# Will this change to a Trainium2 kernel pass its check?

The kernel runs 3 model parts in a row (gemma, jetmoe, whisper) on the 8 cores of one Trainium2 chip. It is written with Tile and Bass and kept as a source tree under src/, which a build step joins into one file. The check builds it, runs it in the instruction-level simulator with the race detector on, and compares the outputs with a reference. The source before the change passes.

## The change

~~~diff
--- a/src/common/plan.py
+++ b/src/common/plan.py
@@ -31,8 +31,10 @@
 }
 DENSE = {"w": (110592, 24576), "hid": (143232, 11264), "x": (188416, 19712)}
 WHISPER = {
-    "remote": (0, 32768),
-    "first": (32768, 57344),
+    "remote": (24576, 32768),
+    "first": (57344, 16384),
+    "second": (0, 24576),
+    "third": (73728, 16384),
     "memT": (90112, 15360),
     "late": (106496, 28672),
     "early": (135168, 8064),
@@ -46,7 +48,7 @@
     "gain": (2, 3), "y": (2, 3), "row_y": 1, "row_x": 1, "sum_y": 0, "sum_x": 6, "x1T": 0, "r2": 6,
     "w_gate": (4, 2), "w_up": (5, 3),
     "w_gate_piped": (0, 2, 4), "w_up_piped": (1, 3, 5),
-    "y2": (6, 5), "row_z": (0, 0, 0, 1), "sum_z": (7, 2, 7, 0),
+    "part": (6, 1, 5), "y2": (2, 2, 2, 7), "row_z": 0, "sum_z": (7, 7, 7, 0),
 }
 DOWN_BANKS = ((0, 3), (3, 3), (6, 3), (9, 3), (12, 2), (14, 2))
 CUT_BANKS = ({"vector": 0, "scalar": 1}, {"vector": 2, "scalar": 3}, {"vector": 4}, {"scalar": 5})
@@ -64,10 +66,11 @@
 }
 KV_BANKS = [2, 3, 4]
 KV_BANKS_BESIDE_SCORES = [6, 7]
-check_apart([JETMOE[r] for r in ("ws", "early", "late")], [GEMMA[r] for r in ("hid0", "h2", "wo")])
-check_apart([WHISPER[r] for r in ("first", "memT", "early")], [JETMOE[r] for r in ("recv", "ws", "keep")])
+FIRST = ("first", "second", "third")
+check_apart([JETMOE[r] for r in ("ws", "early", "late")], [GEMMA[r] for r in ("hid0", "h2", "hid3", "wo")])
+check_apart([WHISPER[r] for r in (*FIRST, "memT", "early")], [JETMOE[r] for r in ("recv", "ws", "keep")])
 check_apart([JETMOE[r] for r in ("mine0", "mine2")], [*DENSE.values(), *(WHISPER[r] for r in WHISPER)])
-check_apart([WHISPER[r] for r in ("remote", "first", "memT", "early")], DENSE.values())
+check_apart([WHISPER[r] for r in ("remote", *FIRST, "memT", "early")], DENSE.values())
 check_apart([JETMOE["x"], JETMOE["next"]], [*DENSE.values(), *(WHISPER[r] for r in WHISPER if r != "x")])
 assert GEMMA_Y == JETMOE["x"] and JETMOE["next"] == WHISPER["x"]
 
--- a/src/gemma/config.py
+++ b/src/gemma/config.py
@@ -8,6 +8,7 @@
 FF = 9216
 FC = FF // N_CORES
 NG = 3
+NF = 9
 EPS = 1e-6
 ROOT_D = 1.0 / 48.0
 CAP = 50.0
@@ -15,7 +16,8 @@
 BIG = 3.0e38
 def input_shard_spec():
     return {
-        **cut("w_q w_k w_v w_o w_gate w_up w_down", None, EIGHT),
+        **cut("w_q w_k w_v w_o w_gate w_up", None, EIGHT),
+        **cut("w_down", EIGHT, None),
         **cut("g_a2 g_m g_m2", EIGHT),
     }
 
--- a/src/gemma/loads.py
+++ b/src/gemma/loads.py
@@ -1,7 +1,7 @@
 import concourse.bass as bass
 from src.common.base import N_CORES, P
 from src.common.stream import in_steps, row, runs, tiles_of, whole
-from src.gemma.config import COLS, KD, NT
+from src.gemma.config import COLS, D, KD, NT
 from src.gemma.plan import gate_up_columns
 def rest(k, which):
     w, pieces = k.w_rest[which], []
@@ -43,13 +43,11 @@
         loads.append(main_rows(k, name, w, slice(384 * g, 384 * (g + 1)), 8))
     k.stream.load(f"ld_gu{g}", loads, after=after)
 def load_down(k, places):
-    rows = k.ins["w_down"].rearrange("(n i p) c -> n p i c", p=P, i=2)
-    loads = []
+    rows, loads = tiles_of(k.ins["w_down"]), []
     for region, count in places:
         for _ in range(count):
-            n = len(k.w_down) // 2
-            w = k.tile(region, f"w_down{n}", [P, 2, COLS])
-            k.w_down += [w[:, 0, :], w[:, 1, :]]
-            loads.append(whole(w, rows[n]))
+            n = len(k.w_down)
+            k.w_down.append(k.tile(region, f"w_down{n}", [P, D]))
+            loads.append(whole(k.w_down[n], rows[:, n, :]))
     k.stream.load(f"ld_down{len(k.w_down)}", loads)
 
--- a/src/gemma/mlp.py
+++ b/src/gemma/mlp.py
@@ -1,6 +1,7 @@
 from src.common.base import ACTF, ALU, N_CORES, P, SP, ts
-from src.common.matmul import accumulate, accumulate_in_parts
-from src.gemma.config import COLS, D, KD, NG
+from src.common.evacuate import copy
+from src.common.matmul import accumulate
+from src.gemma.config import COLS, D, KD, NF
 from src.gemma.norm import add_residual, scale, weigh
 def operands(k, name, g, t, j):
     f = P * (3 * g + j)
@@ -19,12 +20,11 @@
     nc.vector.tensor_tensor(out=gate[:], in0=ps["w_gate"][:], in1=r2, op=ALU.mult)
     nc.scalar.activation(out=gelu[:], in_=gate[:], func=ACTF.Gelu_apprx_tanh)
     nc.vector.tensor_tensor(out=up[:], in0=ps["w_up"][:], in1=r2, op=ALU.mult)
-    h = k.hid_mine[n % len(k.hid_mine)]
-    nc.vector.tensor_tensor(out=h[:], in0=gelu[:], in1=up[:], op=ALU.mult)
+    nc.vector.tensor_tensor(out=k.hid[t, g][:], in0=gelu[:], in1=up[:], op=ALU.mult)
 def gate_up_pipeline(k, g, t, n):
     nc, names = k.nc, ("w_gate", "w_up")
     ps = {name: k.bank(name + "_piped", [P, 3, P], turn=n) for name in names}
-    gate, gelu, up, h = k.gate, k.gelu[n % 2], k.up[n % 2], k.hid_mine[n % len(k.hid_mine)]
+    gate, gelu, up, h = k.gate, k.gelu[n % 2], k.up[n % 2], k.hid[t, g]
     pe, dve, act = range(3)
     read = [*(k.w_all[name, g] for name in names), *k.w_rest.values(), k.h_main[t], k.h_rest[t]]
     r2 = k.r2[:, t : t + 1, :].to_broadcast([P, 3, P])
@@ -44,16 +44,22 @@
         s.wait(nc.vector, activated, s.mark(scaled_up, dve, [ps["w_up"], k.r2]))
         hidden = nc.vector.tensor_tensor(out=h[:], in0=gelu[:], in1=up[:], op=ALU.mult)
         s.mark(hidden, dve, [gelu, up, h])
-def send_hidden(k, g, t, n):
-    k.ex_hid.gather(k.hid[t, g][:], k.hid_mine[n % len(k.hid_mine)][:])
-ORDER = [(g, r, j) for g in range(NG) for r in range(N_CORES) for j in range(3)]
-LAST_GROUP = (NG - 1) * N_CORES * 3
-SHARE_BEHIND, FINISH_BEHIND = 8, 60
-CUTS = ((LAST_GROUP,), (LAST_GROUP, LAST_GROUP + SHARE_BEHIND), (SHARE_BEHIND,), (SHARE_BEHIND, FINISH_BEHIND))
+FINISH_BEHIND, SUM_BEHIND, SHARE_BEHIND = 3, 5, 6
 def down(k, t):
+    part = k.y_part[t % 2]
+    for owner in range(N_CORES):
+        if owner in (FINISH_BEHIND, SUM_BEHIND, SHARE_BEHIND):
+            yield
+        ps = k.bank("part", [P, COLS], turn=N_CORES * t + owner)
+        cols = ts(owner, COLS)
+        last = accumulate(k.nc, ps[:], [(k.hid[t, n // 3][:, n % 3, :], k.w_down[n][:, cols]) for n in range(NF)])
+        if t == 0 and owner == 0:
+            k.hidden_used = last
+        copy(k.nc, ("vector", "scalar")[owner % 2], part[:, owner, :], ps[:])
+    k.ex_out.scatter(k.y_parts[t][:], part[:], "R p S c -> S p R c")
+def total(k, t):
     y = k.bank("y2", [P, COLS], turn=t)
-    pairs = [(k.hid[t, g][:, r, j, :], k.w_down[9 * r + 3 * g + j]) for g, r, j in ORDER]
-    yield from accumulate_in_parts(k.nc, y[:], pairs, CUTS[t])
+    accumulate(k.nc, y[:], [(k.const.ident[:], k.y_parts[t][:, r, :]) for r in range(N_CORES)])
     weigh(k, t, "z", y[:], k.g_m2[:], k.zg[t][:])
 def finish(k, t):
     add_residual(k, t, "z", k.y_mine[t][:], k.zg[t][:], k.x1[:, t, :])
@@ -61,7 +67,7 @@
 def send_residual(k, t):
     k.ex_out.gather(k.y_all[t][:], k.x1[:, t, :])
 def send_unscaled(k, t):
-    k.ex_out.gather(k.zg_all[:], k.zg[t][:])
+    k.ex_last.gather(k.zg_all[:], k.zg[t][:])
 def finish_here(k, t, first):
     y, zg = (tile[:].rearrange("p r c -> p (r c)") for tile in (k.y_all[t], k.zg_all))
     r = scale(k, t, "z")
--- a/src/gemma/order.py
+++ b/src/gemma/order.py
@@ -10,7 +10,7 @@
 from src.gemma.config import COLS, D, KD, NG, NT
 from src.gemma.loads import load_attention, load_columns, load_down, load_first_group, load_gate_up
 from src.gemma.mlp import (
-    down, finish, finish_here, gate_up, gate_up_pipeline, send_hidden, send_residual, send_unscaled, store,
+    down, finish, finish_here, gate_up, gate_up_pipeline, send_residual, send_unscaled, store, total,
 )
 from src.gemma.norm import make_gain, make_row_gain, share
 from src.gemma.oproj import mlp_input, mlp_scale, output_projection, residual
@@ -99,8 +99,8 @@
     residual(k, 2)
     share(k, 1, "x")
 def first_group(k):
-    k.free("hid0", "hid1", "hid2", "hid3")
-    k.hid = {(t, g): k.tile(f"hid{t}", f"hid{t}{g}", [P, N_CORES, 3, P]) for t in range(NT) for g in range(NG)}
+    k.free("hid3")
+    k.hid = {(t, g): k.tile("hid3", f"hid{t}{g}", [P, 3, P]) for t in range(NT) for g in range(NG)}
     s = [mlp_scale(k, t) for t in range(NT)]
     u = [gate_up(k, 0, t, t) for t in range(NT)]
     run(u[0], 1)
@@ -113,66 +113,62 @@
     mlp_input(k, 3)
     play((u[1], 1), s[0], u[0], (u[1], 1), (s[1], 1), (u[1], 1), s[1], u[1], (u[2], 3), (s[2], 1))
     k.ex.settle()
-    k.ex_hid = Exchange(k.net, [tile[:] for tile in k.hid.values()], sends=12, lanes=5, stream="hid")
     load_gate_up(k, 2, None)
     k.free("wo")
-    load_down(k, [("wo", 8)])
-    send_hidden(k, 0, 0, 0)
-    send_hidden(k, 0, 1, 1)
-    play((u[3], 1), s[2], u[2])
-    send_hidden(k, 0, 2, 2)
-    play((u[3], 1), (s[3], 1), (u[3], 1), s[3], u[3])
-    send_hidden(k, 0, 3, 3)
+    load_down(k, [("wo", 2)])
+    play((u[3], 1), s[2], u[2], (u[3], 1), (s[3], 1), (u[3], 1), s[3], u[3])
     k.free("w0")
-    load_down(k, [("w0", 21)])
+    load_down(k, [("w0", 5), ("hid3", 2)])
 def other_groups(k):
     for n in range(NT, NG * NT):
         g, t = divmod(n, NT)
-        if n >= len(k.hid_mine):
-            k.ex_hid.release(k.hid_mine[n % len(k.hid_mine)])
         gate_up_pipeline(k, g, t, n)
-        send_hidden(k, g, t, n)
         if n == 7:
-            k.free("w1")
-            load_down(k, [("w1", 7)])
             yield
 def output(k, first):
-    k.free("w2", "wr")
+    k.free("h2", "hid0", "w1", "w2", "wr")
     k.y_mine = [k.tile("w2", f"y_mine{t}", [P, COLS]) for t in range(NT - 1)]
     k.row["z"] = k.tile("w2", "row_z", [P, P], F32)
     k.y_all = [k.tile("w2", f"y{t}", [P, N_CORES, COLS], at=GEMMA_Y[0] - GEMMA["w2"][0] + t * 2 * D) for t in range(NT)]
-    k.zg = [k.tile("wr", f"zg{t}", [P, COLS], F32) for t in range(NT - 1)] + [k.tile("wr", "zg3", [P, COLS])]
-    k.zg_all = k.tile("wr", "zg_all", [P, N_CORES, COLS])
-    k.rows["z"] = k.tile("wr", "rows_z", [P, P], F32)
-    k.ex_out = Exchange(k.net, [tile[:] for tile in (*k.y_all, k.rows["z"], k.zg_all)], sends=9, lanes=9, stream="out")
+    places = (("w1", None), ("wr", None), ("hid0", None), ("h2", 8192))
+    k.y_parts = [k.tile(r, f"y_parts{t}", [P, N_CORES, COLS], at=at) for t, (r, at) in enumerate(places)]
+    k.y_part = [k.tile(r, f"y_part{n}", [P, N_CORES, COLS], at=at) for n, (r, at) in enumerate((("h2", 12800), ("wr", None)))]
+    k.zg = [k.tile("w1", f"zg{t}", [P, COLS], F32) for t in range(NT - 1)] + [k.tile("h2", "zg3", [P, COLS], at=17408)]
+    k.rows["z"] = k.tile("hid0", "rows_z", [P, P], F32)
+    written = [tile[:] for tile in (*k.y_parts, *k.y_all, k.rows["z"])]
+    k.ex_out = Exchange(k.net, written, sends=12, lanes=9, stream="out")
     products = [down(k, t) for t in range(NT)]
-    k.hidden_sent = next(products[0])
-    run(products[1], 1)
+    run(products[0])
     yield
-    run(products[0])
     for t in (1, 2, 3):
+        run(products[t], 1)
+        if t > 1:
+            finish(k, t - 2)
+        run(products[t], 1)
+        total(k, t - 1)
         run(products[t], 1)
         share(k, t - 1, "z")
         if t == 1:
-            k.ex_hid.settle()
             k.ex.settle()
         if t == 2:
             send_residual(k, 3)
         if t == 3:
-            finish(k, 0)
-            finish(k, 1)
             k.ex_out.release(k.x1)
+            k.free("wr")
+            k.zg_all = k.tile("wr", "zg_all", [P, N_CORES, COLS])
+            k.ex_last = Exchange(k.net, [k.zg_all[:]], sends=1, lanes=1, stream="last")
         yield
-        if t == 3:
-            run(products[t], 1)
-            finish(k, 2)
         run(products[t])
     yield
+    finish(k, 2)
+    yield
+    total(k, 3)
     share(k, 3, "z")
     send_unscaled(k, 3)
     yield
     yield from finish_here(k, 3, first)
     k.ex_out.settle()
+    k.ex_last.settle()
 def handed(k):
     return Handed([tile[:].rearrange("p r c -> p (r c)") for tile in k.y_all])
 
--- a/src/gemma/plan.py
+++ b/src/gemma/plan.py
@@ -19,7 +19,6 @@
     lay("keep", F32, sx=[P, NT], sx_eps=[P, NT], ra=[P, NT], r2=[P, NT, P], diag=[P, P], gate=[P, 3, P])
     lay("keep", F32, st=(2, [P, 8]), shares=(NT, [P, 8]), r=(NT, [P, 8]))
     lay("keep", x1T=(NT, [P, 2, P]), x1rT=(NT, [16, 2, P]), gelu=(2, [P, 3, P]), up=(2, [P, 3, P]))
-    lay("keep", hid_mine=(5, [P, 3, P]))
     k.row = {n: k.tile("keep", f"row_{n}", [P, P], F32) for n in "yx"}
     k.rows = {n: k.tile("keep", f"rows_{n}", [P, P], F32) for n in "yx"}
     k.w_rest = {name: k.tile("wr", f"{name}_rest", [P, 2, FC]) for name in ("w_gate", "w_up")}
--- a/src/jetmoe/config.py
+++ b/src/jetmoe/config.py
@@ -34,8 +34,8 @@
     + [(16, 3, 12, 4), (19, 2, 12, 4), (21, 1, 12, 4)]
 )
 SPENT_FROM = len(DOWN) - RING
-RING_PARTS = (0, 2, 6, RING, 2 * N_PIECES + len(DOWN))
-BESIDE = dict(dmas=4, flight=6)
+RING_AT = (3, 4, 5, 6, 7, 8, 0, 1, 2, 9, 10)
+RING_PARTS = (0, 6, 7, RING, 2 * N_PIECES + len(DOWN))
 COMPLETE = (9, 11, 14, 14)
 SEND_BEHIND = COMPLETE[1]
 FSJ = FSL // 16
--- a/src/jetmoe/loads.py
+++ b/src/jetmoe/loads.py
@@ -1,16 +1,16 @@
 import concourse.bass as bass
 from src.common.base import P, ts
 from src.common.stream import in_steps, runs, tiles_of, whole
-from src.jetmoe.config import BESIDE, DOWN, E, FSJ, N_PIECES, ND, OWN, PIECE, RING, RING_PARTS, TB
+from src.jetmoe.config import DOWN, E, FSJ, N_PIECES, ND, OWN, PIECE, RING_PARTS, TB
 def load_shared(k):
     slices = [in_steps(k.ws[:, n], runs(k.ins[name], ND), 4)[1] for n, name in enumerate(("w_sg", "w_su"))]
-    k.stream.load("shared", [([k.ws], slices[0] + slices[1])], flight=BESIDE["flight"])
+    k.stream.load("shared", [([k.ws], slices[0] + slices[1])])
 def load_shared_down(k):
     k.stream.load("shared_down", [whole(k.wsd, runs(k.ins["w_sd"], FSJ))])
 def load_routed(k, part, after=None):
     pieces = weight_pieces(k.ins)
     lo, hi = RING_PARTS[part], RING_PARTS[part + 1]
-    k.stream.load(f"routed{part}", [(k.ring, pieces[lo:hi])], after=after, **(BESIDE if hi < RING else {}))
+    k.stream.load(f"routed{part}", [(k.ring, pieces[lo:hi])], after=after)
 def load_small(k):
     nc, ins = k.nc, k.ins
     k.space.lay(k, "early", gT16=[P, ND], gates_own=[OWN, E])
--- a/src/jetmoe/order.py
+++ b/src/jetmoe/order.py
@@ -29,9 +29,10 @@
     place_tiles(k)
     load_small(k)
     load_shared(k)
+    load_routed(k, 0)
     make_constants(k)
 def prefetch(k, after):
-    load_routed(k, 0, after)
+    load_routed(k, 1, after)
     k.nc.scalar.preload_act_table(ACTF.Silu)
     make_zeros(k, "late")
 def receive(k, handed):
@@ -59,13 +60,14 @@
     between()
     transpose_half(k, b, 1, "scalar")
     gather_tile(k, b)
-def last_tiles(k):
+def third_tile(k):
     sum_squares(k, 0)
     gather_tile(k, 2)
     transpose_half(k, 2, 0, "vector")
     transpose_half(k, 2, 1, "scalar")
     sum_squares(k, 1)
     norm_scales(k, 0)
+def last_tile(k):
     gather_tile(k, 3)
     for b in (2, 3):
         sum_squares(k, b)
--- a/src/jetmoe/plan.py
+++ b/src/jetmoe/plan.py
@@ -3,7 +3,7 @@
 from src.common.sections import Signals
 from src.common.stream import Ring
 from src.jetmoe.config import (
-    batch_width, BATCHES, CAP, D, DSL, E, FSJ, FSL, N_BANKS, N_GROUPS, ND, NEXT_D, NF, OWN, PIECE, RING, STRIDE, T,
+    batch_width, BATCHES, CAP, D, DSL, E, FSJ, FSL, N_BANKS, N_GROUPS, ND, NEXT_D, NF, OWN, PIECE, RING_AT, STRIDE, T,
     TB,
 )
 MINE1 = 16384
@@ -24,7 +24,7 @@
     lay("keep", hs=(2, [P, FSL]), s_send=[P, TB, DSL], wsd=[P, FSJ, DSL])
     k.junk = k.tile("keep", "junk", [P, D], at=KEEP_JUNK)
     lay("early", gates=[P, TB, E])
-    k.ring = Ring(k.tc, [k.tile("ring", f"ring{i}", [P, PIECE]) for i in range(RING)])
+    k.ring = Ring(k.tc, [k.tile("ring", f"ring{i}", [P, PIECE], at=2 * PIECE * at) for i, at in enumerate(RING_AT)])
     lay("hs_all", hs_all=[P, FSJ, T])
     lay("next", x_next=[P, NEXT_D])
     k.y_recv = [k.tile("recv", f"y_recv{i}", [P, 2, batch_width(i)]) for i in batches]
--- a/src/schedule.py
+++ b/src/schedule.py
@@ -23,20 +23,20 @@
     run(mlp)
     jetmoe.route(j, 0)
     run(tail, 1)
-    jetmoe.prefetch(j, after=g.hidden_sent)
+    jetmoe.prefetch(j, after=g.hidden_used)
     jetmoe.receive(j, gemma.handed(g))
     for t in range(3):
         run(tail, 1)
-        if t == 0:
-            jetmoe.load_routed(j, 1)
-        else:
+        if t > 0:
             jetmoe.route(j, t)
     run(tail, 1)
     jetmoe.tile_ahead(j, 0, between=lambda: run(tail, 1))
     jetmoe.tile_ahead(j, 1)
     run(tail, 1)
+    jetmoe.third_tile(j)
+    run(tail, 1)
     jetmoe.load_routed(j, 2, after=g.last_sum)
-    jetmoe.last_tiles(j)
+    jetmoe.last_tile(j)
     run(tail)
     jetmoe.connect(j)
     for t in range(4):
--- a/src/whisper/loads.py
+++ b/src/whisper/loads.py
@@ -3,7 +3,8 @@
 from src.whisper.config import CW, D, IN_FLIGHT, LAST, LATE_IN_FLIGHT, NC, NF, NK, NM, UP
 def vectors(k):
     k.space.lay(k, "first", rowsA=[2, D], b_qkv=[1, 3, CW], b_ck=[1, 320])
-    k.space.lay(k, "first", rowsB=[4, D], rowsO=[3, CW], b_cv=[1, 320], b_cq=[1, CW], b_up=[1, UP])
+    k.space.lay(k, "first", rowsO=[3, CW], b_cv=[1, 320], b_cq=[1, CW], b_up=[1, UP])
+    k.space.lay(k, "second", rowsB=[4, D])
     def rows(tile, names):
         return [tile], [(tile[n : n + 1], row(k.ins[s][:])) for n, s in enumerate(names.split())]
     qkv = [k.b_qkv], [(k.b_qkv[:, n], row(k.ins["b_" + s][:])) for n, s in enumerate("qkv")]
@@ -15,10 +16,10 @@
     heads, own = (2, [P, 5, 320]), [P, NK, CW]
     first, rest = vectors(k)
     k.mem = [k.tile("first", "mem0", [P, D])]
-    k.space.lay(k, "first", w_ck=heads, w_qkv=(3, own))
-    k.mem += [k.tile("first", f"mem{f}", [P, D]) for f in range(1, NF)]
-    k.space.lay(k, "first", w_cv=heads, w_cq=own)
-    k.space.lay(k, "first", w_oO=[P, NC, CW], w_oC=[P, 2, CW])
+    k.space.lay(k, "first", w_ck=heads)
+    k.space.lay(k, "second", w_qkv=(3, own), w_oO=[P, NC, CW], w_oC=[P, 2, CW])
+    k.mem += [k.tile("second" if f < 4 else "third", f"mem{f}", [P, D]) for f in range(1, NF)]
+    k.space.lay(k, "third", w_cv=heads, w_cq=own)
     memr = tiles_of(ins["mem"])
     wck, wcv = runs(ins["w_ck"], NK), runs(ins["w_cv"], NK)
     wo = ins["w_o"][:, :].rearrange("(i r) c -> r i c", r=320)
--- a/src/whisper/order.py
+++ b/src/whisper/order.py
@@ -38,7 +38,7 @@
     rows_sent = yield
     load_frames(k, rows_sent)
     k.nc.scalar.preload_act_table_set("natural_log_exp_and_others")
-    make_zeros(k, "first")
+    make_zeros(k, "second")
     keep_warm(k, 9, 7)
     core_registers(k)
     constants(k)
--- a/src/whisper/vectors.py
+++ b/src/whisper/vectors.py
@@ -13,7 +13,7 @@
     nc.vector.memset(k.second[:, 1:2], 1.0)
     k.eps = k.tile("first", "eps", [P, 1], F32)
     nc.vector.memset(k.eps[:], EPS)
-    k.space.lay(k, "first", QA=[P, 120], QB=[P, 120], QC=[P, 120])
+    k.space.lay(k, "third", QA=[P, 120], QB=[P, 120], QC=[P, 120])
     for t in (k.QA, k.QB, k.QC):
         nc.vector.memset(t[:], 0.0)
 def more_constants(k):
@@ -29,7 +29,8 @@
     k.mark["cleared"] = k.nc.gpsimd.memset(k.OUT[:], 0.0)
 def row_tables(k):
     pool = k.nc.gpsimd
-    k.space.lay(k, "first", sel=[120, 2, 128], tok=[120, 2, T], tokC=[120, TC])
+    k.space.lay(k, "third", sel=[120, 2, 128], tok=[120, 2, T])
+    k.tokC = k.tile("first", "tokC", [120, TC])
     pool.memset(k.sel[:], 1.0)
     pool.memset(k.tok[:], 0.0)
     pool.memset(k.tokC[:], 0.0)
~~~

## Review

The diff replaces one output Exchange by ex_out (sends 12, lanes 9) and a later ex_last (sends 1, lanes 1, stream "last"), and changes which tiles each receives. Where in src/ is Exchange defined, and which lines construct it or call gather, scatter, release and settle?

~~~text
$ grep -rnE 'Exchange\(|class Exchange|\.scatter\(|\.release\(|\.settle\(|\.gather\(' src
src/jetmoe/shared.py:66:    return k.ex.scatter(sx, k.s_send[:], "R (S i) b f -> S (i b) R f", announce=False, lane=False)
src/jetmoe/order.py:77:    k.ex = Exchange(k.net, remote, sends=3 + len(BATCHES) + 2, lanes=len(BATCHES) + 1)
src/jetmoe/order.py:120:    k.ex.settle()
src/jetmoe/order.py:126:    k.ex_root = Exchange(k.net, [k.y[:]], sends=len(BATCHES) * TB, lanes=len(BATCHES), stream="root")
src/jetmoe/combine.py:9:    return k.ex.scatter(k.y_recv[i][:], k.y_send[i][:], pattern, announce=False, lane=i > 0)
src/whisper/cross_attn.py:89:    k.ex.gather(k.CO[:], k.cmixO[:])
src/whisper/cross_attn.py:90:    k.ex.gather(k.CM[:], k.cmixC[:])
src/whisper/mlp.py:103:    k.ex.scatter(k.Y3[:], parts, "R (S s) f -> S (R s) f", sizes=dict(s=16))
src/whisper/order.py:49:    k.ex = Exchange(k.net, [tile[:] for tile in k.remote], sends=20, lanes=1, tally=True)
src/whisper/order.py:52:    k.background.settle()
src/whisper/order.py:54:    k.ex.settle()
src/whisper/order.py:56:    k.background.settle()
src/whisper/order.py:107:    k.background.settle()
src/whisper/order.py:115:    k.background.settle()
src/whisper/order.py:119:    bg.settle()
src/whisper/order.py:130:    bg.settle()
src/whisper/order.py:174:    k.ex.settle()
src/whisper/self_attn.py:92:    k.ex.gather(k.MO[:], k.mixO[:])
src/gemma/mlp.py:48:    k.ex_hid.gather(k.hid[t, g][:], k.hid_mine[n % len(k.hid_mine)][:])
src/gemma/mlp.py:60:    k.ex_out.gather(k.y_all[t][:], k.y_mine[t][:])
src/gemma/mlp.py:62:    k.ex_out.gather(k.y_all[t][:], k.x1[:, t, :])
src/gemma/mlp.py:64:    k.ex_out.gather(k.zg_all[:], k.zg[t][:])
src/gemma/order.py:28:    k.ex = Exchange(k.net, [tile[:] for tile in early], sends=24, lanes=6, stream="early")
src/gemma/order.py:115:    k.ex.settle()
src/gemma/order.py:116:    k.ex_hid = Exchange(k.net, [tile[:] for tile in k.hid.values()], sends=12, lanes=5, stream="hid")
src/gemma/order.py:132:            k.ex_hid.release(k.hid_mine[n % len(k.hid_mine)])
src/gemma/order.py:147:    k.ex_out = Exchange(k.net, [tile[:] for tile in (*k.y_all, k.rows["z"], k.zg_all)], sends=9, lanes=9, stream="out")
src/gemma/order.py:157:            k.ex_hid.settle()
src/gemma/order.py:158:            k.ex.settle()
src/gemma/order.py:164:            k.ex_out.release(k.x1)
src/gemma/order.py:175:    k.ex_out.settle()
src/gemma/attention.py:41:    k.ex.gather(k.mixT[t][:], k.mix[t][:])
src/gemma/oproj.py:24:    k.ex.gather(k.h_main[t][:].rearrange("p (R j) q -> p R j q", j=2), a[:])
src/common/steps.py:25:            self.settle()
src/common/exchange.py:14:class Exchange:
src/common/norms.py:49:    exchange.gather(shares, st)
~~~

Exchange is defined at src/common/exchange.py:14, and src/gemma/order.py:28, :116 and :147 construct it for gemma. The diff changes the sends and the tile list at :147, keeps 9 lanes, and adds a second exchange before the first is settled. How does the class count sends, take lanes and announce arrivals?

~~~text
$ cat -n src/common/exchange.py | sed -n '1,80p'
1	import concourse.bass as bass
2	from concourse.kernels.custom_comms import collective
3	from src.common.base import ALL, ALU
4	from src.common.peers import Peers
5	RING = 51
6	EVERY_ENGINE = 16
7	class Net:
8	    def __init__(self, tc):
9	        self.tc, self.nc, self.peers, self.opened = tc, tc.nc, Peers(tc), 0
10	    def block(self, buffers, slots, stream):
11	        n = slots if self.opened else RING
12	        self.opened += 1
13	        return self.tc.collective(replica_groups=ALL, shared_outs=list(buffers), sems=n, stream=stream)
14	class Exchange:
15	    def __init__(self, net, buffers, sends, lanes, stream=None, tally=False):
16	        self.tc, self.nc, self.peers = net.tc, net.nc, net.peers
17	        self.block = net.block(buffers, sends + lanes, stream)
18	        self.cc = self.block.__enter__()
19	        slots = list(self.cc.sems)[-(sends + lanes) :]
20	        self.arrivals, self.lanes, self.tally = slots[:sends], slots[sends:], tally
21	        self.unread = []
22	        self.to_root = []
23	        self.at_root = []
24	    def _lane(self, wanted=True):
25	        if not wanted:
26	            return None
27	        lane = self.lanes.pop(0)
28	        self.lanes.append(lane)
29	        while not self.tally and any(u[0] is lane for u in self.unread):
30	            self._settle_oldest()
31	        return lane
32	    def _close(self):
33	        if self.block is not None:
34	            self.block.__exit__(None, None, None)
35	            self.block = None
36	    def _sent(self, lane, count, sources):
37	        self._close()
38	        if lane is not None:
39	            self.unread.append((lane, count, sources))
40	    @property
41	    def last_send(self):
42	        return self.cc.last_trigger
43	    def everyone(self, dst, src, announce=True, lane=True, **pattern):
44	        arrived, lane = self.arrivals.pop(0), self._lane(lane)
45	        how = {} if lane is None else {"local_sem": lane}
46	        inc = self.cc.remote_dma_broadcast_einops(dst, src, remote_sem=arrived, **how, **pattern)
47	        self._sent(lane, self.nc.gpsimd.remote_dma_broadcast_local_sem_inc, [src])
48	        if announce:
49	            self.announce((arrived, inc, [dst]))
50	        return arrived, inc, [dst]
51	    def scatter(self, dst, src, pattern, **how):
52	        return self.everyone(dst, src, rearrange=pattern, **how)
53	    def gather(self, dst, src):
54	        free = " ".join("abcd"[: len(src.shape) - 1])
55	        return self.everyone(dst, src, repeat=f"R p {free} -> S p R {free}")
56	    def announce(self, arrival):
57	        sem, inc, buffers = arrival
58	        self.cc.wait_inc(sem, inc, acquire=buffers)
59	    def _transfer(self, to, mask, pieces, arrived):
60	        pieces = [([src], [bass.Dst(dst, rid=to.rid, pnc=to.pnc, write_sem=arrived.sem)]) for dst, src in pieces]
61	        return bass.RemoteDMATransfer(dma_engine_mask=mask, pieces=pieces, alu_op=bass.HOSTGEN_ALU_COPY)
62	    def pair(self, moves):
63	        arrived, lane = self.arrivals.pop(0), self._lane()
64	        share = EVERY_ENGINE // len(moves(0))
65	        for arm, rank in self.peers.arms():
66	            transfers = []
67	            for n, (flip, pieces) in enumerate(moves(rank % 2)):
68	                to, mask = self.peers.reach(arm, rank ^ flip)
69	                mine = sum(1 << e for e in range(n * share, (n + 1) * share))
70	                assert mask & mine == mine, (arm.logical, mask)
71	                transfers.append(self._transfer(to, mine, pieces, arrived))
72	            self.cc.remote_dma_fused(transfers, local_sem=lane)
73	        every = [piece for parity in range(2) for _, pieces in moves(parity) for piece in pieces]
74	        self._sent(lane, EVERY_ENGINE, [src for _, src in every])
75	        self.announce((arrived, EVERY_ENGINE, [dst for dst, _ in every]))
76	    def root(self, pieces, buffers, lane=True, own=False, wait=True):
77	        arrived, lane = self.arrivals.pop(0), self._lane(lane)
78	        if lane is not None:
79	            self.to_root.append((lane, [src for _, src in pieces(0)]))
80	        for arm, rank in self.peers.arms():
~~~

Lines 15-58 answered it: arrival semaphores are popped once per send, lanes rotate and settle the oldest when reused, the collective block closes at the first send, and announce at once calls wait_inc with the destination in acquire, so that later accesses to it wait for the arrival. The diff reads x1 and zg through sends and frees wr after release(k.x1). What do settle, release and _settle_oldest wait on, and for which sources?

~~~text
$ cat -n src/common/exchange.py | sed -n '80,150p'
80	        for arm, rank in self.peers.arms():
81	            to, mask = self.peers.reach(arm, 0)
82	            if rank or own:
83	                how = {} if lane is None else {"local_sem": lane}
84	                self.cc.remote_dma_fused([self._transfer(to, mask, pieces(rank), arrived)], **how)
85	            if not rank and wait:
86	                self._wait_at_root(arrived, own, mask, buffers)
87	        self._close()
88	        if not wait:
89	            self.at_root.append((arrived, own))
90	    def _wait_at_root(self, arrived, own, mask, buffers):
91	        increments = self.peers.root_increments + own * mask.bit_count()
92	        self.cc.wait_inc(arrived, increments, acquire=list(buffers))
93	    def root_arrived(self, buffers):
94	        for arm, rank in self.peers.arms():
95	            mask = self.peers.reach(arm, 0)[1]
96	            sent = [s for s, (_, own) in zip(self.to_root, self.at_root) if rank or own]
97	            for lane in {id(lane): lane for lane, _ in sent}.values():
98	                sources = [sources for other, sources in sent if other is lane]
99	                count = len(sources) * mask.bit_count()
100	                self.cc.wait_inc(lane, count, acquire_for_writing=sum(sources, []), block_collective=True)
101	            for arrived, own in () if rank else self.at_root:
102	                self._wait_at_root(arrived, own, mask, buffers)
103	        self.at_root, self.to_root = [], []
104	    def _settle_oldest(self):
105	        lane, count, sources = self.unread.pop(0)
106	        self.cc.wait_inc(lane, count, acquire_for_writing=sources, block_collective=True)
107	    def release(self, tile):
108	        while any(src.tensor.name == tile[:].tensor.name for u in self.unread for src in u[2]):
109	            self._settle_oldest()
110	    def settle(self):
111	        if self.tally and self.unread:
112	            sources = [src for u in self.unread for src in u[2]]
113	            self.unread = [(self.unread[0][0], sum(u[1] for u in self.unread), sources)]
114	        while self.unread:
115	            self._settle_oldest()
116	def sum_over_cores(tc, part, total):
117	    collective(tc, "AllReduce", ALU.add, ALL, ins=[part], outs=[total])
118	def gather_over_cores(tc, part, every):
119	    collective(tc, "AllGather", ALU.bypass, ALL, ins=[part], outs=[every])
~~~

The class lines 15-58 lead back to its users in gemma. The hunks of src/gemma/order.py rewrite first_group, other_groups and output, and set which tiles lie in hid3, w1, wr, h2 and hid0. Which tiles does the early exchange at :28 name?

~~~text
$ cat -n src/gemma/order.py | sed -n '16,95p'
16	from src.gemma.oproj import mlp_input, mlp_scale, output_projection, residual
17	from src.gemma.plan import place_tiles
18	from src.gemma.qkv import (
19	    input_scale, input_stats, load_tables, project_k, project_q, project_v, rotary_tables, rotate_k, transpose_x,
20	)
21	class Gemma(Layer):
22	    def __init__(self, program):
23	        super().__init__(program, "gemma", Space(program.arena, "gemma", GEMMA, GEMMA_BANKS))
24	        self.w_all, self.w_main, self.w_down = {}, {}, []
25	def prologue(k):
26	    place_tiles(k)
27	    early = [*k.k_raw, *k.v, *k.mixT, *k.rows.values(), *k.h_main, *k.h_rest]
28	    k.ex = Exchange(k.net, [tile[:] for tile in early], sends=24, lanes=6, stream="early")
29	    load_attention(k)
30	    load_first_group(k, "w_gate", None)
31	    k.const.make_ones()
32	    load_tables(k)
33	    load_columns(k)
34	    make_zeros(k, "w2")
35	    keep_warm(k, 9, 7)
36	    k.const.make_identity()
37	    make_mask(k)
38	    k.program.rank("gpsimd")
39	    k.ga = make_gain(k, "ga", k.ga_raw[:], [P, KD])
40	    k.const.make_identity32()
41	    transpose_x(k, 0, range(3), "vector")
42	    input_stats(k, 0)
43	    keep_warm(k, 4, 4)
44	    transpose_x(k, 1, (0, 1), "vector")
45	    transpose_x(k, 1, (2,), "scalar")
46	    input_stats(k, 1)
47	    input_scale(k, 0)
48	    project_k(k, 0)
49	    rot = [rotary_tables(k, u) for u in range(2)]
50	    run(rot[0], 1)
51	    keep_warm(k, 7, 4)
52	    project_v(k, 0)
53	    transpose_x(k, 2, (0, 1), "vector")
54	    transpose_x(k, 2, (2,), "scalar")
55	    run(rot[0])
56	    transpose_x(k, 3, (0, 1), "vector")
57	    transpose_x(k, 3, (2,), "scalar")
58	    input_stats(k, 2)
59	    input_stats(k, 3)
60	    rotate_k(k, 0)
61	    project_k(k, 1)
62	    input_scale(k, 1)
63	    project_v(k, 1)
64	    run(rot[1], 1)
65	    return rot[1]
66	def attention(k):
67	    attention_output(k, attend_tiles(k, prologue(k)))
68	def attend_tiles(k, rot1):
69	    q, a = ([stage(k, t) for t in range(NT)] for stage in (project_q, attend))
70	    play(q[0], rot1, (q[1], 1), (a[0], 1), q[1], (a[0], 1), (q[2], 1), (a[1], 1), a[0])
71	    rotate_k(k, 1)
72	    play(q[2], (a[1], 1), (q[3], 2), a[1], (a[2], 1), q[3], lambda: keep_warm(k, 4, 4), (a[2], 1), (a[3], 1), a[2])
73	    k.g_a2, k.g_m2 = make_row_gain(k, "g_a2", 0), make_row_gain(k, "g_m2", 1)
74	    k.gm = make_gain(k, "gm", k.gm_raw[:], [P, 2])
75	    k.gr = make_gain(k, "gr", k.gr_raw[:], [16, 2])
76	    keep_warm(k, 4, 4)
77	    return a[3]
78	def attention_output(k, last):
79	    o = [output_projection(k, t) for t in range(NT)]
80	    play((last, 1), (o[0], 1), last, o[0], (o[1], 1))
81	    share(k, 0, "y")
82	    load_first_group(k, "w_up", k.last_row)
83	    play(o[1], (o[2], 1))
84	    share(k, 1, "y")
85	    run(o[2])
86	    keep_warm(k, 5, 5)
87	    residual(k, 0)
88	    run(o[3], 1)
89	    share(k, 2, "y")
90	    mlp_input(k, 0)
91	    run(o[3])
92	    residual(k, 1)
93	    share(k, 3, "y")
94	    keep_warm(k, 6, 5)
95	    share(k, 0, "x")
~~~

Lines 104-115 show that each settle waits for the lane and then frees its sources, and release settles until the named tile is gone; lines 27-28 of gemma/order.py list the early remote buffers. Those leave the placement open: what are the offsets and sizes of GEMMA, JETMOE and WHISPER regions that the moved tiles use?

~~~text
$ cat -n src/common/plan.py | sed -n '1,76p'
1	from src.common.arena import check_apart
2	CONST = (210688, 2304)
3	GEMMA = {
4	    "h2": (0, 18432),
5	    "hid0": (18432, 18432),
6	    "hid1": (36864, 18432),
7	    "hid2": (55296, 18432),
8	    "hid3": (73728, 18432),
9	    "wo": (92160, 9216),
10	    "wr": (101376, 9216),
11	    "w0": (110592, 24576),
12	    "w1": (135168, 24576),
13	    "w2": (159744, 24576),
14	    "keep": (184320, 26368),
15	}
16	GEMMA_Y = (162176, 18432)
17	JETMOE = {
18	    "ring": (0, 90112),
19	    "hs_all": (90112, 11264),
20	    "mine2": (105472, 1024),
21	    "mine0": (159744, 1536),
22	    "xT": (110592, 16384),
23	    "recv": (126976, 8192),
24	    "rows": (135168, 8064),
25	    "ws": (143232, 11264),
26	    "early": (154496, 5248),
27	    "x": (162176, 18432),
28	    "late": (180608, 3712),
29	    "keep": (184320, 23808),
30	    "next": (208128, 2560),
31	}
32	DENSE = {"w": (110592, 24576), "hid": (143232, 11264), "x": (188416, 19712)}
33	WHISPER = {
34	    "remote": (0, 32768),
35	    "first": (32768, 57344),
36	    "memT": (90112, 15360),
37	    "late": (106496, 28672),
38	    "early": (135168, 8064),
39	    "wide": (143232, 15744),
40	    "work": (180608, 27520),
41	    "x": (208128, 2560),
42	}
43	GEMMA_BANKS = {
44	    "xT": (0, 1, 6), "rot": 7, "k": 2, "v": 3, "q": (4, 5),
45	    "scores": 6, "turned": 1, "mix": 7,
46	    "gain": (2, 3), "y": (2, 3), "row_y": 1, "row_x": 1, "sum_y": 0, "sum_x": 6, "x1T": 0, "r2": 6,
47	    "w_gate": (4, 2), "w_up": (5, 3),
48	    "w_gate_piped": (0, 2, 4), "w_up_piped": (1, 3, 5),
49	    "y2": (6, 5), "row_z": (0, 0, 0, 1), "sum_z": (7, 2, 7, 0),
50	}
51	DOWN_BANKS = ((0, 3), (3, 3), (6, 3), (9, 3), (12, 2), (14, 2))
52	CUT_BANKS = ({"vector": 0, "scalar": 1}, {"vector": 2, "scalar": 3}, {"vector": 4}, {"scalar": 5})
53	TURN_BANKS = ((6, 7), (6, 7), (0, 1), (4, 5))
54	SUM_BANKS = ({"vector": 2, "scalar": 3}, {"vector": 6, "scalar": 7}, {"vector": 6}, {"scalar": 7})
55	WHISPER_BANKS = {
56	    "b_qkv": 2, "columns": 5,
57	    "x_own": 3, "hT": (7, 5), "qk": 6, "v": 7, "qk_turned": 5, "qkc_turned": 7,
58	    "self_scores": (6, 5, 7), "self_P": 6, "self_mix": 5,
59	    "project": (5, 6), "gram": 7,
60	    "memT": (0, 1),
61	    "cq_rows": 0, "cq_gb": 5, "cq": 7, "cq_turned": 7, "cqc": 5,
62	    "scores": (0, 3), "P": (0, 1, 3, 4), "norm": 0, "mix": 2, "mix_c": 5,
63	    "up_gb": 4, "x2_turned": 7, "up": (0, 1, 2, 3, 4), "ln3": 6, "down": (7, 5, 0), "reduce": 4,
64	}
65	KV_BANKS = [2, 3, 4]
66	KV_BANKS_BESIDE_SCORES = [6, 7]
67	check_apart([JETMOE[r] for r in ("ws", "early", "late")], [GEMMA[r] for r in ("hid0", "h2", "wo")])
68	check_apart([WHISPER[r] for r in ("first", "memT", "early")], [JETMOE[r] for r in ("recv", "ws", "keep")])
69	check_apart([JETMOE[r] for r in ("mine0", "mine2")], [*DENSE.values(), *(WHISPER[r] for r in WHISPER)])
70	check_apart([WHISPER[r] for r in ("remote", "first", "memT", "early")], DENSE.values())
71	check_apart([JETMOE["x"], JETMOE["next"]], [*DENSE.values(), *(WHISPER[r] for r in WHISPER if r != "x")])
72	assert GEMMA_Y == JETMOE["x"] and JETMOE["next"] == WHISPER["x"]
~~~

Beside the region map, the placement depends on what gemma lays in each region at the start, because output now puts y_parts, y_part, zg and rows_z into w1, wr, hid0 and h2. Which tiles does place_tiles put in keep, wr, hid0 to hid3, h2 and w0 to w2, and with what sizes?

~~~text
$ cat -n src/gemma/plan.py | sed -n '1,60p'
1	from functools import partial
2	from src.common.base import F32, N_CORES, P, ts
3	from src.gemma.config import COLS, D, FC, HD, KD, NT, T
4	def place_tiles(k):
5	    lay = partial(k.space.lay, k)
6	    lay("hid0", x=(NT, [P, D]))
7	    lay("hid1", xT=(2, [P, KD, 256]))
8	    lay("hid2", wq=[P, KD, HD], wk=[P, KD, P], wv=[P, KD, P])
9	    lay("hid3", mixT=(NT, [P, N_CORES, 2, P]))
10	    lay("wo", wo=[P, 16, COLS])
11	    lay("h2", h_main=(NT, [P, 16, P]), h_rest=(NT, [P, 2, P]))
12	    lay("w1", rot_raw=[P, 2, NT, P], g2_raw=[1, 2, COLS], cs=[P, 3, T], rot=[P, 2, NT, P])
13	    lay("w1", k_raw=(2, [P, 2, 256]), kT=(2, [P, 2, 256]), v=(2, [P, 2, 2, P]))
14	    lay("w1", tmp_k=(2, [P, 2, 256]), tmp_q=(2, [P, 2, P]), q_raw=(2, [P, 2, P]))
15	    lay("w2", k_mine=(2, [P, 256]), v_mine=(2, [P, 2, P]), qT=(NT, [P, 2, P]), mix=(NT, [P, 2, P]))
16	    lay("w2", F32, tanh=(2, [P, 384]), yg=(NT, [P, COLS]))
17	    lay("w2", p=(2, [P, 384]), pT=(2, [P, 384]), junk_x=[P, D])
18	    lay("keep", ga_raw=[P, KD], xs=[P, NT, COLS], gm_raw=[P, 2], gr_raw=[16, 2], junk=[P, COLS], x1=[P, NT, COLS])
19	    lay("keep", F32, sx=[P, NT], sx_eps=[P, NT], ra=[P, NT], r2=[P, NT, P], diag=[P, P], gate=[P, 3, P])
20	    lay("keep", F32, st=(2, [P, 8]), shares=(NT, [P, 8]), r=(NT, [P, 8]))
21	    lay("keep", x1T=(NT, [P, 2, P]), x1rT=(NT, [16, 2, P]), gelu=(2, [P, 3, P]), up=(2, [P, 3, P]))
22	    lay("keep", hid_mine=(5, [P, 3, P]))
23	    k.row = {n: k.tile("keep", f"row_{n}", [P, P], F32) for n in "yx"}
24	    k.rows = {n: k.tile("keep", f"rows_{n}", [P, P], F32) for n in "yx"}
25	    k.w_rest = {name: k.tile("wr", f"{name}_rest", [P, 2, FC]) for name in ("w_gate", "w_up")}
26	    for name in ("w_gate", "w_up"):
27	        gate_up_columns(k, name, 0)
28	def gate_up_columns(k, name, g):
29	    w = k.w_all[name, g] = k.tile(f"w{g}", f"{name}{g}", [P, 16, 384])
30	    k.w_main[name, g] = [w[:, :, ts(j, P)] for j in range(3)]
31	    return w
~~~

The changed output rewrites the interleaving that src/schedule.py drives through run(tail), and adds h2, hid0 and w1 to its free call. What did first_group, other_groups and output do before, and in which order did down, share, finish, settle and release stand around each yield?

~~~text
$ cat -n src/gemma/order.py | sed -n '96,175p'
96	    mlp_input(k, 1)
97	    load_gate_up(k, 1, k.last_x1T)
98	    keep_warm(k, 4, 5)
99	    residual(k, 2)
100	    share(k, 1, "x")
101	def first_group(k):
102	    k.free("hid0", "hid1", "hid2", "hid3")
103	    k.hid = {(t, g): k.tile(f"hid{t}", f"hid{t}{g}", [P, N_CORES, 3, P]) for t in range(NT) for g in range(NG)}
104	    s = [mlp_scale(k, t) for t in range(NT)]
105	    u = [gate_up(k, 0, t, t) for t in range(NT)]
106	    run(u[0], 1)
107	    share(k, 2, "x")
108	    mlp_input(k, 2)
109	    run(u[0], 1)
110	    residual(k, 3)
111	    play((u[0], 1), (s[0], 1))
112	    share(k, 3, "x")
113	    mlp_input(k, 3)
114	    play((u[1], 1), s[0], u[0], (u[1], 1), (s[1], 1), (u[1], 1), s[1], u[1], (u[2], 3), (s[2], 1))
115	    k.ex.settle()
116	    k.ex_hid = Exchange(k.net, [tile[:] for tile in k.hid.values()], sends=12, lanes=5, stream="hid")
117	    load_gate_up(k, 2, None)
118	    k.free("wo")
119	    load_down(k, [("wo", 8)])
120	    send_hidden(k, 0, 0, 0)
121	    send_hidden(k, 0, 1, 1)
122	    play((u[3], 1), s[2], u[2])
123	    send_hidden(k, 0, 2, 2)
124	    play((u[3], 1), (s[3], 1), (u[3], 1), s[3], u[3])
125	    send_hidden(k, 0, 3, 3)
126	    k.free("w0")
127	    load_down(k, [("w0", 21)])
128	def other_groups(k):
129	    for n in range(NT, NG * NT):
130	        g, t = divmod(n, NT)
131	        if n >= len(k.hid_mine):
132	            k.ex_hid.release(k.hid_mine[n % len(k.hid_mine)])
133	        gate_up_pipeline(k, g, t, n)
134	        send_hidden(k, g, t, n)
135	        if n == 7:
136	            k.free("w1")
137	            load_down(k, [("w1", 7)])
138	            yield
139	def output(k, first):
140	    k.free("w2", "wr")
141	    k.y_mine = [k.tile("w2", f"y_mine{t}", [P, COLS]) for t in range(NT - 1)]
142	    k.row["z"] = k.tile("w2", "row_z", [P, P], F32)
143	    k.y_all = [k.tile("w2", f"y{t}", [P, N_CORES, COLS], at=GEMMA_Y[0] - GEMMA["w2"][0] + t * 2 * D) for t in range(NT)]
144	    k.zg = [k.tile("wr", f"zg{t}", [P, COLS], F32) for t in range(NT - 1)] + [k.tile("wr", "zg3", [P, COLS])]
145	    k.zg_all = k.tile("wr", "zg_all", [P, N_CORES, COLS])
146	    k.rows["z"] = k.tile("wr", "rows_z", [P, P], F32)
147	    k.ex_out = Exchange(k.net, [tile[:] for tile in (*k.y_all, k.rows["z"], k.zg_all)], sends=9, lanes=9, stream="out")
148	    products = [down(k, t) for t in range(NT)]
149	    k.hidden_sent = next(products[0])
150	    run(products[1], 1)
151	    yield
152	    run(products[0])
153	    for t in (1, 2, 3):
154	        run(products[t], 1)
155	        share(k, t - 1, "z")
156	        if t == 1:
157	            k.ex_hid.settle()
158	            k.ex.settle()
159	        if t == 2:
160	            send_residual(k, 3)
161	        if t == 3:
162	            finish(k, 0)
163	            finish(k, 1)
164	            k.ex_out.release(k.x1)
165	        yield
166	        if t == 3:
167	            run(products[t], 1)
168	            finish(k, 2)
169	        run(products[t])
170	    yield
171	    share(k, 3, "z")
172	    send_unscaled(k, 3)
173	    yield
174	    yield from finish_here(k, 3, first)
175	    k.ex_out.settle()
~~~

Old order.py:132 calls ex_hid.release before hid_mine is overwritten. New down writes y_part[t % 2] with no such release: y_part0 for t=2 after its scatter for t=0. Open hazards: that overwrite, y_part1 used after free("wr"), region claims, nested blocks. What does the library do with acquire_for_writing and an unsettled source?

~~~text
$ grep -rnE 'acquire_for_writing|block_collective|local_sem: |unacquired|def wait_inc' lib/concourse
(library or docs, not printed)
~~~

Besides the library's treatment of sources, the meaning of k.free and the claim of a region by a later layer must be settled, because down(3) still writes y_part1 after free("wr"). The import at plan.py:1 names src/common/arena.py. What do free and tile do with tiles and bytes that are still used?

~~~text
$ cat -n src/common/arena.py | sed -n '1,80p'
1	from src.common.base import BF16, BYTES, F32, product
2	SBUF_BYTES = 212992
3	N_BANKS = 8
4	BANK_BYTES = 2048
5	def rounded(n, to=32):
6	    return (n + to - 1) // to * to
7	def overlap(a, b):
8	    return a[0] < b[0] + b[1] and b[0] < a[0] + a[1]
9	def check_apart(one, other):
10	    shared = [(a, b) for a in one for b in other if overlap(a, b)]
11	    assert not shared, shared
12	class Arena:
13	    def __init__(self, sbuf, psum):
14	        self.sbuf, self.psum, self.count = sbuf, psum, 0
15	    def place(self, name, shape, dtype, at):
16	        size = product(shape[1:]) * BYTES[dtype]
17	        assert 0 <= at and at + size <= SBUF_BYTES and at % 32 == 0, (name, at, size)
18	        return self.sbuf.tile(list(shape), dtype, name=name, offset=at)
19	    def bank(self, name, shape, dtype, bank):
20	        size = product(shape[1:]) * BYTES[dtype]
21	        assert bank * BANK_BYTES + size <= N_BANKS * BANK_BYTES, (name, bank, size)
22	        self.count += 1
23	        return self.psum.tile(list(shape), dtype, name=f"{name}_{self.count}", offset=bank * BANK_BYTES)
24	class Space:
25	    def __init__(self, arena, layer, regions, banks):
26	        self.arena, self.layer, self.regions, self.banks = arena, layer, regions, banks
27	        ranges = sorted(regions.values())
28	        for n, one in enumerate(ranges):
29	            check_apart([one], ranges[n + 1 :])
30	        assert sum(ranges[-1]) <= SBUF_BYTES, (layer, ranges[-1])
31	        self.used = dict.fromkeys(regions, 0)
32	    def tile(self, region, name, shape, dtype=BF16, at=None):
33	        first, size = self.regions[region]
34	        need = rounded(product(shape[1:]) * BYTES[dtype])
35	        if at is None:
36	            at = self.used[region]
37	            self.used[region] += need
38	        assert at + need <= size, (self.layer, region, name, at, need, size)
39	        return self.arena.place(f"{self.layer}_{name}", shape, dtype, first + at)
40	    def lay(self, owner, region, dtype=BF16, **shapes):
41	        for name, shape in shapes.items():
42	            if isinstance(shape, tuple):
43	                tiles = [self.tile(region, f"{name}{i}", shape[1], dtype) for i in range(shape[0])]
44	            else:
45	                tiles = self.tile(region, name, shape, dtype)
46	            setattr(owner, name, tiles)
47	    def free(self, *regions):
48	        for region in regions:
49	            self.used[region] = 0
50	    def bank(self, role, shape, dtype=F32, turn=0):
51	        banks = role if isinstance(role, int) else self.banks[role]
52	        if not isinstance(banks, int):
53	            banks = banks[turn % len(banks)]
54	        return self.arena.bank(f"{self.layer}_{role}", shape, dtype, banks)
~~~

arena.py:47-49 shows free resets the placement offset alone; zg_all at wr+0 then overlays y_parts1 and leaves y_part1 at wr+4608. The grep named, among others, lib/concourse/tile.py:607-806 and open_sends.py:656. What does tile.py require before a source is overwritten?

~~~text
$ cat -n lib/concourse/tile.py | sed -n '602,681p'
(library or docs, not printed)
~~~

tile.py:632-645 says that with local_sem, Tile does not follow the completion of a send, and the kernel has to announce its increment with a wait_inc that names the sources in acquire_for_writing. The first share and the later finish stand around the reuse of y_part0, and by the imports norm.py holds share and the add_residual that finish calls. Does share or add_residual settle a lane, or make Vector or Activation wait for peers before down(2) writes?

~~~text
$ cat -n src/gemma/norm.py | sed -n '1,70p'
1	from src.common.base import ALU, F32, P
2	from src.common.matmul import spread_row
3	from src.common.norms import rsqrt_of_shares, share_column, square_sum
4	from src.gemma.config import COLS, EPS, ROOT_D
5	def make_gain(k, name, raw, shape):
6	    gain = k.tile("keep", name, shape, F32)
7	    k.nc.vector.tensor_scalar_add(gain[:], raw, 1.0)
8	    return gain
9	def make_row_gain(k, name, i):
10	    ps = k.bank("gain", [P, COLS], turn=i)
11	    spread_row(k.nc, ps[:], k.g2_raw[:, i, :], k.const)
12	    return make_gain(k, name, ps[:], [P, COLS])
13	def own_squares(k, values, total):
14	    square_sum(k.nc, k.junk[:, 0 : values.shape[1]], values, total, scale=ROOT_D)
15	def share(k, t, n):
16	    i, exchange = "yxz".index(n), k.ex_out if n == "z" else k.ex
17	    rows = k.rows[n][32 * t : 32 * t + 8, :]
18	    row = k.row[n][32 * t : 32 * t + 1, :]
19	    k.last_row = share_column(k, exchange, k.shares[t][:, i : i + 1], row, rows, f"row_{n}", turn=t)
20	def scale(k, t, n):
21	    eight, i = slice(32 * t, 32 * t + 8), "yxz".index(n)
22	    r = k.r[t][:, 2 * i : 2 * i + 2]
23	    return rsqrt_of_shares(k, k.rows[n][eight, :], k.const.ones32[eight, 0:1], r, EPS, f"sum_{n}", turn=t)
24	def weigh(k, t, n, y, gain, out):
25	    i = "yxz".index(n)
26	    own_squares(k, y, k.shares[t][:, i : i + 1])
27	    k.nc.vector.tensor_tensor(out=out, in0=y, in1=gain, op=ALU.mult)
28	def add_residual(k, t, n, out, y, x):
29	    k.nc.vector.scalar_tensor_tensor(out=out, in0=y, scalar=scale(k, t, n), in1=x, op0=ALU.mult, op1=ALU.add)
~~~

The gemma share delegates to share_column, which it imports from src/common/norms.py. Does that helper release or settle anything on the exchange before or after its send, which could cover the earlier scatter of y_part0?

~~~text
$ cat -n src/common/norms.py | sed -n '25,75p'
25	    k.nc.tensor.matmul(ps[:], column, k.const.ident32[:], start=True, stop=True)
26	    last = copy(k.nc, "scalar", row, ps[:])
27	    exchange.everyone(rows, row, repeat="R p q -> S (R p) q")
28	    return last
29	def rsqrt_of_shares(k, rows, ones, scratch, eps, bank, turn=0):
30	    ps = k.bank(bank, [P, 1], turn=turn)
31	    k.last_sum = k.nc.tensor.matmul(ps[:], rows, ones, start=True, stop=True)
32	    k.nc.vector.tensor_scalar_add(scratch[:, 0:1], ps[:], eps)
33	    rsqrt_by_power(k.nc, scratch[:, 1:2], scratch[:, 0:1], k.const)
34	    return scratch[:, 1:2]
35	def share_moments(k, exchange, halves, width, st, junk, shares, bank):
36	    nc, tokens = k.nc, halves[0].shape[1]
37	    gram = k.bank(bank, [tokens, tokens + 1])
38	    for n, half in enumerate(halves):
39	        how = dict(stop=n == len(halves) - 1, skip_group_check=True)
40	        nc.tensor.matmul(gram[:, 0:tokens], lhsT=half, rhs=half, start=n == 0, **how)
41	        ones = k.const.ones[0 : half.shape[0], 0:1]
42	        nc.tensor.matmul(gram[:, tokens : tokens + 1], lhsT=half, rhs=ones, start=False, **how)
43	    nc.vector.scalar_tensor_tensor(
44	        out=junk, in0=gram[:, 0:tokens], scalar=1.0 / width, in1=k.const.ident32[:tokens, :tokens], op0=ALU.mult,
45	        op1=ALU.mult, accum_out=st[:, 1:2],
46	    )
47	    total = gram[:, tokens : tokens + 1]
48	    nc.vector.tensor_scalar(out=st[:, 0:1], in0=total, scalar1=-1.0 / width, scalar2=None, op0=ALU.mult)
49	    exchange.gather(shares, st)
50	def shared_moments(nc, tile, shares):
51	    nc.vector.tensor_reduce(out=tile[:, 0:2], in_=shares.rearrange("t r c -> t c r"), axis=AX.X, op=ALU.add)
52	    return tile[:, 0:1]
53	def variance(nc, tile, eps):
54	    nmean, square, mean, var = (tile[:, n : n + 1] for n in range(4))
55	    nc.vector.tensor_scalar(out=mean, in0=nmean, scalar1=-1.0, scalar2=None, op0=ALU.mult)
56	    nc.vector.scalar_tensor_tensor(out=var, in0=nmean, scalar=mean, in1=square, op0=ALU.mult, op1=ALU.add)
57	    nc.vector.tensor_scalar(out=var, in0=var, scalar1=0.0, scalar2=eps, op0=ALU.max, op1=ALU.add)
58	    return var
59	def diagonal_rest(nc, out, ident, column, high):
60	    return nc.vector.scalar_tensor_tensor(
61	        out=out, in0=ident, scalar=column, in1=high, op0=ALU.mult, op1=ALU.subtract
62	    )
63	def spread_diagonals(k, role, diagonals, ones):
64	    ps = k.bank(role, [P, diagonals[0].shape[1]])
65	    accumulate(k.nc, ps[:], [(ones, diagonal) for diagonal in diagonals])
66	    return ps
~~~

norm.py:15-29 and norms.py:25-34 gave no settle or release call: share forms a row and sends it, and the wait for peers' rows comes with scale in finish(0). The reuse of y_part0 is the hazard that likely fires on the lines read; placements in JETMOE and the open ex_last block stay likely harmless but unproved. Does the check report an unordered write of y_part0 against the scatter?

## Verdict

1. The change sums partial products: down(t) copies eight PSUM results into y_part[t % 2] with Vector and Activation, then scatters that tile. Two tiles serve t = 0 to 3.
2. Before, hid_mine was reused only after ex_hid.release (gemma/order.py:131-132), which settles lanes (exchange.py:104-109).
3. The new scatter takes a local_sem lane (exchange.py:43-47). tile.py:632-645 says Tile tracks no completion then; the kernel must announce it with acquire_for_writing.
4. Sends on ex_out before down(2) writes y_part0 are scatter 0, share 0 and scatter 1: three, with nine lanes, so _lane settles nothing (exchange.py:24-31). k.ex.settle concerns another exchange. The first ex_out.release, for x1, comes at t = 3 after six owners of down(3) were copied.
5. total(0) waits for arrivals at this core, which do not show that peers' slices of its own y_part0 were read. share 0 forms its row and sends it, with no settle or release call (norms.py:25-28); the wait for peers' rows is in finish(0) through scale, behind owners 0 to 2 of down(2). Those copies overwrite y_part0 unordered with scatter 0's reads. y_part1 likewise.
6. free only resets an offset (arena.py:47-49); zg_all at wr+0 misses y_part1 at wr+4608, closed. The wo, w0 and hid3 tiles fit. Ring claims by JETMOE, PSUM banks, WHISPER regions and the open ex_last block were not followed to the end: open, judged less weighty.
7. The race detector likely reports step 5.

Forecast: data race.

## The check

~~~text
tile_stack_gemma_jetmoe_whisper.py: 50 modules, 3115 lines
E   concourse.bass_interp.WorkerRaceCondition: Worker process crashed during simulation: 1 (exit code 1), 2 (exit code 1), 3 (exit code 1), 4 (exit code 1), 5 (exit code 1), 6 (exit code 1), 7 (exit code 1), 8 (exit code 1)
E   Worker 1 raised bass_rust.RaceCondition: Single-core race (core 0)
E   WRITE(gemma_y_part0_3429) without proper synchronization with prior op READ(gemma_y_part0_3429) that updates collective_12_88 to 16, but this WRITE only waited on collective_12_88 >= 0. The prior op reads the source of core 0's remote-DMA group 26: 1 of 8 directions arrived; core 0 semaphore 101: arrival value 16, this WRITE is ordered after 16 (semaphore values counted in increments since the start of the program).
E   Prior Instruction I-3527 :  PL RemoteDMABroadcastHostgenTriggerAnt wait:S[monotonic_254]>=R[Pool_monotonic_254_cnt] out=[dt.bfloat16@gemma_y_parts0_3425_set:[[2304, 128], [1, 2304]]] in=[dt.bfloat16@gemma_y_part0_3429_set:[[2304, 128], [1, 2304]]] contiguous_bytes=576 remote_sem=101 remote_sem_name=collective_0_88 local_sem_update=SyncUpdate(sync_type='semaphore', id=113, ant_name='collective_12_88', update_mode='sem-add-imm', update_value=16, update_reg=None) src_stride_d=576 src_stride_i=262144 src_stride_j=0 dst_stride_s=576 dst_stride_i=262144 dst_stride_j=0 dim_i=128 dim_j=1 dst_shared=False cce=0 cce_dtype=0 replica_group_size=8 port_peer_only=False  layer=timed_kernel
E   Current Instruction I-3653 : DVE TensorCopy wait:S[PE_88]>=1110 out=[dt.bfloat16@gemma_y_part0_3429_set:[[2304, 128], [1, 288]]] in=[dt.float32@gemma_part_123_3643_set:[[288, 128], [1, 288]]]  update:S[DVE_88]++1 layer=timed_kernel
E   Prior READ AP: PhysicalAccessPattern(ap=[[2304, 128], [1, 288]], offset=0, dtype=dt.bfloat16, dynamic_ap_info=None, memref='gemma_y_part0_3429', memsetref='gemma_y_part0_3429_set', shape_register=None, bass_ap=None)
E   Current WRITE AP: PhysicalAccessPattern(ap=[[2304, 128], [1, 288]], offset=0, dtype=dt.bfloat16, dynamic_ap_info=None, memref='gemma_y_part0_3429', memsetref='gemma_y_part0_3429_set', shape_register=None, bass_ap=None)
E   Shadow view of prior READ:1381
E   Shadow view of current WRITE:1381
E   Prior Instruction Traceback:
E     File "test_sim_stack_gemma_jetmoe_whisper.py", line 1161, in test_tile_stack_gemma_jetmoe_whisper
E       _rtest()
E     File "test_sim_stack_gemma_jetmoe_whisper.py", line 867, in test_tile_stack_gemma_jetmoe_whisper
E       _ret = tile_stack_gemma_jetmoe_whisper_kernel(tc, ins, outs)
E     File "src/main.py:11, in tile_stack_gemma_jetmoe_whisper_kernel
E       schedule__run_layers(common_program__Program(tc, ins, outs, list(SPECS), sbuf, psum))
E     File "src/schedule.py:10, in schedule__run_layers
E       schedule__gemma_to_jetmoe(g, j)
E     File "src/schedule.py:25, in schedule__gemma_to_jetmoe
E       common_steps__run(tail, 1)
E     File "src/common/steps.py:4, in common_steps__run
E       next(steps)
E     File "src/gemma/order.py:141, in gemma_order__output
E       common_steps__run(products[0])
E     File "src/common/steps.py:4, in common_steps__run
E       next(steps)
E     File "src/gemma/mlp.py:59, in gemma_mlp__down
E       k.ex_out.scatter(k.y_parts[t][:], part[:], "R p S c -> S p R c")
E     File "src/common/exchange.py:52, in scatter
E       return self.everyone(dst, src, rearrange=pattern, **how)
E     File "src/common/exchange.py:46, in everyone
E       inc = self.cc.remote_dma_broadcast_einops(dst, src, remote_sem=arrived, **how, **pattern)
E     File "concourse/tile.py", line 989, in remote_dma_broadcast_einops
E     File "concourse/bass.py", line 830, in remote_dma_broadcast_einops
E   Current Instruction Traceback:
E     File "test_sim_stack_gemma_jetmoe_whisper.py", line 1161, in test_tile_stack_gemma_jetmoe_whisper
E       _rtest()
E     File "test_sim_stack_gemma_jetmoe_whisper.py", line 867, in test_tile_stack_gemma_jetmoe_whisper
...
E     File "src/common/evacuate.py:4, in common_evacuate__copy
E       return nc.vector.tensor_copy(out, src)
E   caused by RuntimeError: in instruction I-3653: OpDebugInfo(OpDebugInfoData { op_name: None, tensorizer_id: None, filename: Some("tile_stack_gemma_jetmoe_whisper.py"), lineno: Some(584), bass_funcname: Some("common_evacuate__copy"), kernel_name: Some("test_tile_stack_gemma_jetmoe_whisper:timed_kernel"), 
E   (The other workers' errors are in this exception's `raised`, and on stderr.)
1 failed
~~~

## Finding the cause

The output named y_part0: Vector's copy wrote it while core 0's scatter still read it, with the lane semaphore waited for at 0. The cause points to down in src/gemma/mlp.py. What do the lines of down look like where part is chosen, and does a line there settle the lane of the previous scatter?

~~~text
$ cat -n src/gemma/mlp.py | sed -n '45,84p'
45	        hidden = nc.vector.tensor_tensor(out=h[:], in0=gelu[:], in1=up[:], op=ALU.mult)
46	        s.mark(hidden, dve, [gelu, up, h])
47	FINISH_BEHIND, SUM_BEHIND, SHARE_BEHIND = 3, 5, 6
48	def down(k, t):
49	    part = k.y_part[t % 2]
50	    for owner in range(N_CORES):
51	        if owner in (FINISH_BEHIND, SUM_BEHIND, SHARE_BEHIND):
52	            yield
53	        ps = k.bank("part", [P, COLS], turn=N_CORES * t + owner)
54	        cols = ts(owner, COLS)
55	        last = accumulate(k.nc, ps[:], [(k.hid[t, n // 3][:, n % 3, :], k.w_down[n][:, cols]) for n in range(NF)])
56	        if t == 0 and owner == 0:
57	            k.hidden_used = last
58	        copy(k.nc, ("vector", "scalar")[owner % 2], part[:, owner, :], ps[:])
59	    k.ex_out.scatter(k.y_parts[t][:], part[:], "R p S c -> S p R c")
60	def total(k, t):
61	    y = k.bank("y2", [P, COLS], turn=t)
62	    accumulate(k.nc, y[:], [(k.const.ident[:], k.y_parts[t][:, r, :]) for r in range(N_CORES)])
63	    weigh(k, t, "z", y[:], k.g_m2[:], k.zg[t][:])
64	def finish(k, t):
65	    add_residual(k, t, "z", k.y_mine[t][:], k.zg[t][:], k.x1[:, t, :])
66	    k.ex_out.gather(k.y_all[t][:], k.y_mine[t][:])
67	def send_residual(k, t):
68	    k.ex_out.gather(k.y_all[t][:], k.x1[:, t, :])
69	def send_unscaled(k, t):
70	    k.ex_last.gather(k.zg_all[:], k.zg[t][:])
71	def finish_here(k, t, first):
72	    y, zg = (tile[:].rearrange("p r c -> p (r c)") for tile in (k.y_all[t], k.zg_all))
73	    r = scale(k, t, "z")
74	    for cols in (slice(0, first), slice(first, D)):
75	        k.nc.vector.scalar_tensor_tensor(
76	            out=y[:, cols], in0=zg[:, cols], scalar=r, in1=y[:, cols], op0=ALU.mult, op1=ALU.add
77	        )
78	        yield
79	def store(k, t):
80	    for _, rank in k.net.peers.arms([SP]):
81	        if not rank:
82	            k.stream.store([(k.out[ts(t, P), :], k.y_all[t][:].rearrange("p r c -> p (r c)"))])
~~~

The message shows that the failing write waited for collective_12 at 0 where the scatter raises it to 16. Where in the changed output do down(2) and down(3) start relative to the sends, release(k.x1) and the opening of ex_last, and would a settle there fall outside the open block?

~~~text
$ cat -n src/gemma/order.py | sed -n '118,176p'
118	    load_down(k, [("wo", 2)])
119	    play((u[3], 1), s[2], u[2], (u[3], 1), (s[3], 1), (u[3], 1), s[3], u[3])
120	    k.free("w0")
121	    load_down(k, [("w0", 5), ("hid3", 2)])
122	def other_groups(k):
123	    for n in range(NT, NG * NT):
124	        g, t = divmod(n, NT)
125	        gate_up_pipeline(k, g, t, n)
126	        if n == 7:
127	            yield
128	def output(k, first):
129	    k.free("h2", "hid0", "w1", "w2", "wr")
130	    k.y_mine = [k.tile("w2", f"y_mine{t}", [P, COLS]) for t in range(NT - 1)]
131	    k.row["z"] = k.tile("w2", "row_z", [P, P], F32)
132	    k.y_all = [k.tile("w2", f"y{t}", [P, N_CORES, COLS], at=GEMMA_Y[0] - GEMMA["w2"][0] + t * 2 * D) for t in range(NT)]
133	    places = (("w1", None), ("wr", None), ("hid0", None), ("h2", 8192))
134	    k.y_parts = [k.tile(r, f"y_parts{t}", [P, N_CORES, COLS], at=at) for t, (r, at) in enumerate(places)]
135	    k.y_part = [k.tile(r, f"y_part{n}", [P, N_CORES, COLS], at=at) for n, (r, at) in enumerate((("h2", 12800), ("wr", None)))]
136	    k.zg = [k.tile("w1", f"zg{t}", [P, COLS], F32) for t in range(NT - 1)] + [k.tile("h2", "zg3", [P, COLS], at=17408)]
137	    k.rows["z"] = k.tile("hid0", "rows_z", [P, P], F32)
138	    written = [tile[:] for tile in (*k.y_parts, *k.y_all, k.rows["z"])]
139	    k.ex_out = Exchange(k.net, written, sends=12, lanes=9, stream="out")
140	    products = [down(k, t) for t in range(NT)]
141	    run(products[0])
142	    yield
143	    for t in (1, 2, 3):
144	        run(products[t], 1)
145	        if t > 1:
146	            finish(k, t - 2)
147	        run(products[t], 1)
148	        total(k, t - 1)
149	        run(products[t], 1)
150	        share(k, t - 1, "z")
151	        if t == 1:
152	            k.ex.settle()
153	        if t == 2:
154	            send_residual(k, 3)
155	        if t == 3:
156	            k.ex_out.release(k.x1)
157	            k.free("wr")
158	            k.zg_all = k.tile("wr", "zg_all", [P, N_CORES, COLS])
159	            k.ex_last = Exchange(k.net, [k.zg_all[:]], sends=1, lanes=1, stream="last")
160	        yield
161	        run(products[t])
162	    yield
163	    finish(k, 2)
164	    yield
165	    total(k, 3)
166	    share(k, 3, "z")
167	    send_unscaled(k, 3)
168	    yield
169	    yield from finish_here(k, 3, first)
170	    k.ex_out.settle()
171	    k.ex_last.settle()
172	def handed(k):
173	    return Handed([tile[:].rearrange("p r c -> p (r c)") for tile in k.y_all])
~~~

The output printed the semaphore that the write lacked, and the cure is likely a wait_inc on the lane before the overwrite. What does wait_inc's own text in lib/concourse/tile.py say about accesses it holds?

~~~text
$ cat -n lib/concourse/tile.py | sed -n '727,806p'
(library or docs, not printed)
~~~

mlp.py:48-59 has no settle of the source, and order.py:143-161 starts down(2) and down(3) before release(k.x1) and ex_last. The same lack may touch zg3 and y_part0 under the JETMOE ring; some routed loads take an after argument. How do the stream's load and Ring order a load?

~~~text
$ grep -rnE 'after|class |def |add_dep|wait' src/common/stream.py
2:from src.common.ordering import start_after
4:def whole(tile, src):
6:def in_steps(tile, src, step):
8:def row(ap):
10:def runs(ap, n):
12:def tiles_of(ap):
14:class Ring:
15:    def __init__(self, tc, slots):
21:    def issue(self, queue, src, shape, dmas=1, flight=None):
28:            queue.wait_ge(self.freed, i - n + 1)
31:                queue.wait_ge(*self.sent[-flight])
37:    def take(self, engine, i):
38:        engine.wait_ge(*self.landed[i])
40:    def next(self, n):
42:    def holding(self, first, last):
44:class Reader:
45:    def __init__(self, ring, engine, signals, first, pieces, per_piece):
48:    def block(self, n):
55:    def used(self, n, instruction, *sems):
59:class Stream:
60:    def __init__(self, tc, sections):
62:    def load(self, name, loads, after=None, flight=SLOTS, **how):
65:            if after is not None:
66:                start_after(self.tc, section.marker, after)
77:                        section.wait(sync, landed[-flight])
80:    def _turn(self):
83:    def aside(self, queue, pieces):
86:    def store(self, pieces, queue=None):
89:    def behind(self, instruction, pieces):
93:                start_after(self.tc, load.ins, instruction)
94:    def one_by_one(self, pieces):
~~~

Besides the stream's handling of after, the position of load_routed(j, 2) among the steps of tail is open. In which order do the yields of output, third_tile, load_routed and last_tile stand in the schedule?

~~~text
$ cat -n src/schedule.py | sed -n '1,60p'
1	from src.common.steps import run
2	from src.gemma import order as gemma
3	from src.jetmoe import order as jetmoe
4	from src.whisper import order as whisper
5	def run_layers(program):
6	    with program.tc.manual_schedule():
7	        g, j, w = gemma.Gemma(program), jetmoe.Jetmoe(program), whisper.Whisper(program)
8	        gemma.attention(g)
9	        gemma.first_group(g)
10	        gemma_to_jetmoe(g, j)
11	        jetmoe.before_routed(j)
12	        jetmoe.routed(j)
13	        jetmoe_to_whisper(j, w)
14	        whisper.self_attention(w)
15	        whisper.self_output(w)
16	        whisper.cross_attention(w)
17	        whisper.cross_mixing(w)
18	        whisper.cross_output(w, stores=lambda: jetmoe.collected(j))
19	def gemma_to_jetmoe(g, j):
20	    mlp, tail = gemma.other_groups(g), gemma.output(g, first=jetmoe.D)
21	    run(mlp, 1)
22	    jetmoe.begin(j)
23	    run(mlp)
24	    jetmoe.route(j, 0)
25	    run(tail, 1)
26	    jetmoe.prefetch(j, after=g.hidden_used)
27	    jetmoe.receive(j, gemma.handed(g))
28	    for t in range(3):
29	        run(tail, 1)
30	        if t > 0:
31	            jetmoe.route(j, t)
32	    run(tail, 1)
33	    jetmoe.tile_ahead(j, 0, between=lambda: run(tail, 1))
34	    jetmoe.tile_ahead(j, 1)
35	    run(tail, 1)
36	    jetmoe.third_tile(j)
37	    run(tail, 1)
38	    jetmoe.load_routed(j, 2, after=g.last_sum)
39	    jetmoe.last_tile(j)
40	    run(tail)
41	    jetmoe.connect(j)
42	    for t in range(4):
43	        gemma.store(g, t)
44	    jetmoe.load_shared_down(j)
45	    jetmoe.load_routed(j, 3)
46	def jetmoe_to_whisper(j, w):
47	    head, tail = whisper.prepare(w), jetmoe.combine(j)
48	    run(head, 1)
49	    run(tail, 1)
50	    head.send(j.rows_sent)
51	    run(tail)
52	    run(head)
53	    jetmoe.fallback(j)
54	    whisper.connect(w, jetmoe.handed(j))
55	    jetmoe.open_root(j)
56	    w.drips += jetmoe.collections(j)
~~~

schedule.py:33-40 shows load_routed(j, 2) after last_sum and before the settles in run(tail), and stream.py:62-66 applies after through start_after, so zg3's order stays open. This patch adds one release ahead of the reuse of y_part. Does the race on y_part0 disappear, and does the check report another fault?

RaceCondition names gemma_y_part0: DVE TensorCopy I-3653 writes it while the scatter I-3527 of down(0) still reads it; the write waits for collective_12 at 0, and the send raises it to 16. down in src/gemma/mlp.py:48-59 takes part = k.y_part[t % 2], so down(2) reuses the tile of down(0) and down(3) that of down(1). The scatter has a local_sem lane, whose completion Tile does not track. Exchange.release is called on ex_out for k.x1 alone, in order.py:156, after down(3) has copied six owners. The line of the change at fault is part = k.y_part[t % 2], written with no release, while the old code released hid_mine before reuse. A release of part before the first copy settles its lane.

~~~diff
--- a/src/gemma/mlp.py
+++ b/src/gemma/mlp.py
@@ -47,6 +47,7 @@
 FINISH_BEHIND, SUM_BEHIND, SHARE_BEHIND = 3, 5, 6
 def down(k, t):
     part = k.y_part[t % 2]
+    k.ex_out.release(part)
     for owner in range(N_CORES):
         if owner in (FINISH_BEHIND, SUM_BEHIND, SHARE_BEHIND):
             yield
~~~

The check likely passes: down(2) settles the lane of scatter 0, down(3) those of share 0 and scatter 1, before the copies. A further race is possible on zg3, whose bytes 17408 to 17984 lie in ring position 2, loaded after last_sum and before ex_last is settled.

~~~text
tile_stack_gemma_jetmoe_whisper.py: 50 modules, 3116 lines
Relative error of output 0 in the simulator: 7.949e-03
Relative error of output 1 in the simulator: 8.996e-03
Relative error of output 2 in the simulator: 1.013e-02
1 passed
~~~

## Why

In the changed src/gemma/mlp.py, down takes part = k.y_part[t % 2], so down(2) fills the tile that down(0) scattered. That scatter takes a local_sem lane, and nothing settled the lane before the copies of down(2). The race detector reported it: DVE TensorCopy I-3653 wrote gemma_y_part0 having waited for collective_12_88 at 0, while the scatter I-3527, which reads the tile, raises it to 16. With only k.ex_out.release(part) added at the head of down, the check passed. The release also precedes the reuse of y_part1, for which no race was printed, so the runs do not isolate that part. In these runs, refilling y_part0 with its scatter's lane unsettled raced, while release before reuse held, for hid_mine in the old source and y_part in the passing version.

Read before the verdict: src/common/exchange.py:1-80, src/common/exchange.py:80-150, src/gemma/order.py:16-95, src/common/plan.py:1-76, src/gemma/plan.py:1-60, src/gemma/order.py:96-175, src/common/arena.py:1-80, lib/concourse/tile.py:602-681, src/gemma/norm.py:1-70, src/common/norms.py:25-75.
